# Will this change to a Trainium2 kernel pass its check?

The kernel runs 3 model parts in a row (lintf, moonenc, read2) on the 8 cores of one Trainium2 chip. It is written with Tile and Bass and kept as a source tree under src/, which a build step joins into one file. The check builds it, runs it in the instruction-level simulator with the race detector on, and compares the outputs with a reference. The source before the change passes.

## The change

~~~diff
--- a/src/moonenc/config.py
+++ b/src/moonenc/config.py
@@ -6,8 +6,9 @@
 ON_ACT = (1, 4)
 GAIN, VEC = 32, 32
 ROW = 64
-PE_A, AC_A, DV_A, PO_A = 5, 5, 12, 3
+PE_A, AC_A, DV_A, PO_A = 5, 4, 12, 3
 PE_B, AC_B, DV_B = 4, 1, 5
-PE_C, AC_C, DV_C, PO_C = 9, 8, 7, 5
-SECOND = (7, 0)
+PE_C, AC_C, DV_C, PO_C = 11, 7, 7, 5
+HALF = 208
+PROJ, SECOND = (1, 3), ((7, 4), (0, 1))
 
--- a/src/moonenc/mlp.py
+++ b/src/moonenc/mlp.py
@@ -17,14 +17,17 @@
     pool.tensor_tensor(lo[:], M.x[:], hi[:], OP.subtract).then_inc(T.poC, 1)
 def opened(K, n):
     K.pe.wait_ge(K.mm.poC, 3 + 2 * n)
-    return [(K.c.ident[: C.OWN, : C.OWN], x[:]) for x in K.m.xs[2 * n : 2 * n + 2]]
+    return [(K.c.ident[: C.OWN, : C.OWN], x) for x in K.m.xs[2 * n : 2 * n + 2]]
+def halves(K, pair):
+    return [(slice(n * C.HALF, (n + 1) * C.HALF), banks.bank(K.pairs, k)[: C.OWN, : C.HALF]) for n, k in enumerate(pair)]
 def merge(K, l, meanwhile):
     pe, act, dve, M, T = K.pe, K.act, K.dve, K.m, K.mm
     pe0, ac0, dv0 = l * C.PE_C, l * C.AC_C, l * C.DV_C
-    acc = banks.bank(K.pairs, 1)[: C.OWN, : C.D]
-    if l == 0:
-        pe.wait_ge(K.lm.y, 1)
-    mm.chain(pe, acc, [(K.c.ident[: C.OWN, : C.OWN], M.x0)] if l == 0 else opened(K, 1), stop=False)
+    sums = halves(K, C.PROJ)
+    pe.wait_ge(K.lm.y, 3 if l else 1)
+    opening = opened(K, 1) if l else [(K.c.ident[: C.OWN, : C.OWN], M.x0)]
+    for at, acc in sums:
+        mm.chain(pe, acc, [(one, x[:, at]) for one, x in opening], stop=False)
     pe.wait_ge(T.land_mix[l], 16)
     x = M.mixA[:].rearrange("p s e -> p (s e)").rearrange("p (c b) -> p b c", b=4)
     for n in range(2):
@@ -40,16 +43,18 @@
     wait_load(K, f"wo{l}")
     pe.wait_ge(T.dvC, dv0 + 1)
     pe.wait_ge(T.acC, ac0 + 1)
-    mm.chain(pe, acc, [(M.mT[:, b, :], M.w["o"][:, b, :]) for b in range(C.KB)], start=False).then_inc(T.peC, 1)
-    dve.wait_ge(T.peC, pe0 + 3)
-    norm.moments(dve, M.st, acc, C.D).then_inc(T.dvC, 1)
-    act.wait_ge(T.dvC, dv0 + 2)
-    act.activation(M.x[:], acc, AF.Copy).then_inc(T.acC, 1)
+    for n, (at, acc) in enumerate(sums):
+        mm.chain(pe, acc, [(M.mT[:, b, :], M.w["o"][:, b, at]) for b in range(C.KB)], start=False).then_inc(T.peC, 1)
+        dve.wait_ge(T.peC, pe0 + 3 + n)
+        norm.moments(dve, M.st[:, n : n + 1], acc, C.HALF).then_inc(T.dvC, 1)
+        act.wait_ge(T.dvC, dv0 + 2 + n)
+        moved = act.activation(M.x[:, at], acc, AF.Copy)
+    moved.then_inc(T.acC, 1)
     meanwhile()
-    normed.rows(K, M.x[:], T.dvC, T.poC, l * C.PO_C, dv0 + 1, (T.acC, ac0 + 2))
+    normed.rows(K, M.x[:], T.dvC, T.poC, l * C.PO_C, dv0 + 2, (T.acC, ac0 + 2))
     if l == 0:
         in_two(K, 0, (T.acC, ac0 + 2))
-    normed.turned(K, M.hM, C.GAIN + 2 * l + 1, 1, T.peC, T.acC, T.dvC, pe0 + 3, ac0 + 2, dv0 + 1)
+    normed.turned(K, M.hM, C.GAIN + 2 * l + 1, 1, T.peC, T.acC, pe0 + 4, (T.dvC, dv0 + 6))
 def hidden(K, l):
     pe, act, M, T = K.pe, K.act, K.m, K.mm
     for name in (f"up{l}0", f"up{l}1", f"b_up{l}"):
@@ -59,40 +64,48 @@
     for g, count in enumerate(C.UP):
         acc = banks.bank(K.pairs, 4 + g)
         for n in range(count):
-            for b in normed.ORDER:
-                if m + n == 0:
-                    normed.wait_block(K, b, T.acC, T.dvC, l * C.AC_C + 2, l * C.DV_C + 1)
+            for b in range(C.KB):
+                if m + n == 0 and b in (0, 3):
+                    pe.wait_ge(*((T.acC, l * C.AC_C + 3) if b else (T.dvC, l * C.DV_C + 7)))
                 k = C.KP + (b == C.KB - 1)
                 w = M.up[:k, b, :].rearrange("p (c m) -> p m c", m=C.HB)[:, m + n, :]
                 out = acc[:, n * C.OWN : (n + 1) * C.OWN]
                 last = pe.matmul(out, w, M.hM[:k, b, :], start=b == 0, stop=b == 3, skip_group_check=True)
         last.then_inc(T.peC, 1)
-        act.wait_ge(T.peC, l * C.PE_C + 6 + g)
+        act.wait_ge(T.peC, l * C.PE_C + 7 + g)
         dst = M.hid[:, m : m + count, :].rearrange("p m t -> p (m t)")
         act.activation(dst, acc[:, : count * C.OWN], AF.Gelu_apprx_tanh).then_inc(T.acC, 1)
         m += count
     act.preload_act_table(AF.Exp)
 def second(K, l):
     pe, dve, M, T = K.pe, K.dve, K.m, K.mm
-    acc = banks.bank(K.pairs, C.SECOND[l])[: C.OWN, : C.D]
+    sums = halves(K, C.SECOND[l])
     row = slice(C.ROW, C.ROW + 1)
     wait_load(K, "b_dn")
-    mm.chain(pe, acc, [(K.c.ones[row, : C.OWN], K.c.rows[row, l * C.D : (l + 1) * C.D])], stop=False)
-    if l == 0:
-        mm.chain(pe, acc, opened(K, 0), start=False, stop=False)
+    pe.wait_ge(T.acC, l * C.AC_C + 4)
+    for at, acc in sums:
+        pairs = [(K.c.ones[row, : C.OWN], K.c.rows[row, l * C.D + at.start : l * C.D + at.stop])]
+        mm.chain(pe, acc, pairs + [(one, x[:, at]) for one, x in (opened(K, 0) if l == 0 else [])], stop=False)
     for n in range(2):
         wait_load(K, f"dn{l}{n}")
     m = 0
     for g, count in enumerate(C.UP):
-        pe.wait_ge(T.acC, l * C.AC_C + 5 + g)
-        last = mm.chain(pe, acc, [(M.hid[:, m + n, :], M.dn[:, m + n, :]) for n in range(count)], start=False, stop=g == 2)
+        pe.wait_ge(T.acC, l * C.AC_C + 4 + g)
+        for at, acc in sums:
+            last = mm.chain(pe, acc, [(M.hid[:, m + n, :], M.dn[:, m + n, at]) for n in range(count)], start=False, stop=g == 2)
+            if g == 2:
+                last.then_inc(T.peC, 1)
         m += count
-    last.then_inc(T.peC, 1)
-    dve.wait_ge(T.peC, l * C.PE_C + 9)
     if l:
-        dve.tensor_tensor(M.y[:], acc, M.x[:], OP.add).then_inc(T.dvC, 1)
+        for n, (at, acc) in enumerate(sums):
+            dve.wait_ge(T.peC, C.PE_C + 10 + n)
+            dve.tensor_tensor(M.y[:, at], acc, M.x[:, at], OP.add).then_inc(T.dvC, 1)
+def result(K):
+    return [(acc, (K.mm.peC, 10 + n)) for n, (_, acc) in enumerate(halves(K, C.SECOND[0]))]
 def kept(K):
-    K.act.wait_ge(K.mm.dvA, C.DV_A + 3)
-    K.act.activation(K.m.x[:], banks.bank(K.pairs, C.SECOND[0])[: C.OWN, : C.D], AF.Copy).then_inc(K.mm.acC, 1)
+    K.act.wait_ge(K.mm.dvA, C.DV_A + 4)
+    for at, acc in halves(K, C.SECOND[0]):
+        moved = K.act.activation(K.m.x[:, at], acc, AF.Copy)
+    moved.then_inc(K.mm.acC, 1)
     in_two(K, 1, (K.mm.acC, C.AC_C), (K.lm.out_b, 16 * 2))
 
--- a/src/moonenc/normed.py
+++ b/src/moonenc/normed.py
@@ -13,40 +13,42 @@
     dve.wait_ge(*ready)
     dve.wait_ge(po, po0 + 1)
     norm.center(dve, M.xh[:], x, M.mv[:, 0:1], M.rstd[:]).then_inc(dv, 1)
-def centered(K, x, dv, po, dv0, moved=None):
-    dve, pool, M = K.dve, K.pool, K.m
-    mean, var = M.mv[:, 0:1], M.mv[:, 1:2]
-    norm.moments(dve, M.st, x, C.D).then_inc(dv, 1)
+def centered(K, parts, dv, po, dv0, moved=None):
+    dve, act, pool, M = K.dve, K.act, K.pool, K.m
+    mean, var, two = M.mv[:, 0:1], M.mv[:, 1:2], len(parts) > 1
+    for n, (x, ready) in enumerate(parts):
+        dve.wait_ge(*ready)
+        last = norm.moments(dve, M.st[:, n : n + 1], x, x.shape[-1])
+    last.then_inc(dv, 1)
     dve.wait_ge(dv, dv0 + 1)
-    dve.bn_aggr(M.mv[:], M.st[:]).then_inc(dv, 1)
+    dve.bn_aggr(M.mv[:], M.st[:, : len(parts)]).then_inc(dv, 1)
     dve.wait_ge(dv, dv0 + 2)
+    x, width = parts[0][0], parts[0][0].shape[-1]
     if moved:
         moved(dv, dv0 + 1)
         dve.wait_ge(K.lm.y, 1)
         x = M.x0
-    dve.tensor_scalar(M.xh[:], x, mean, None, OP.subtract).then_inc(dv, 1)
+    if two:
+        dve.tensor_scalar(M.nmean[:], mean, -1.0, None, OP.mult).then_inc(dv, 1)
+        act.wait_ge(dv, dv0 + 3)
+        act.activation(M.xh[:, width:], parts[1][0], AF.Identity, bias=M.nmean[:]).then_inc(K.mm.acA, 1)
+    dve.tensor_scalar(M.xh[:, :width], x, mean, None, OP.subtract).then_inc(dv, 1)
+    if not two:
+        dve.tensor_scalar(M.nmean[:], mean, -1.0, None, OP.mult).then_inc(dv, 1)
     dve.tensor_scalar(var, var, C.EPS, None, OP.add).then_inc(dv, 1)
-    pool.wait_ge(dv, dv0 + 4)
+    pool.wait_ge(dv, dv0 + 5)
     norm.inverse(pool, M.rstd[:], var, K.c.half[: C.OWN]).then_inc(po, 1)
-def turned(K, out, gain, pair, pe, ac, dv, pe0, ac0, dv0, rows=4):
+def turned(K, out, gain, pair, pe, ac, pe0, *ready):
     x = K.m.xh[:].rearrange("p (c b) -> p b c", b=4)
-    K.pe.wait_ge(dv, dv0 + rows)
-    for n in range(2):
-        bank = banks.half(K.pairs, 2 * pair + n)
-        pairs = [(bank[: C.KP, b * C.OWN : (b + 1) * C.OWN], x[:, 2 * n + b, :]) for b in range(2)]
-        mm.turn(K.pe, K.c.ident, pairs).then_inc(pe, 1)
-    for n, engine, mark in ((0, K.dve, dv), (1, K.act, ac)):
-        bank = banks.half(K.pairs, 2 * pair + n)
-        engine.wait_ge(pe, pe0 + n + 1)
-        for b in range(2):
-            src, dst = bank[: C.KP, b * C.OWN : (b + 1) * C.OWN], out[: C.KP, 2 * n + b, :]
-            at = gain + 4 * (2 * n + b)
-            g = K.c.cols[: C.KP, at : at + 1]
-            if n == 0:
-                K.dve.tensor_scalar(dst, src, g, None, OP.mult).then_inc(mark, 1)
-            else:
-                K.act.activation(dst, src, AF.Copy, scale=g).then_inc(mark, 1)
-ORDER = (0, 2, 1, 3)
-def wait_block(K, b, ac, dv, ac0, dv0):
-    K.pe.wait_ge(dv if b < 2 else ac, dv0 + 5 + b if b < 2 else ac0 + b - 1)
+    for semaphore, count in ready:
+        K.pe.wait_ge(semaphore, count)
+    most, last = (banks.half(K.pairs, 2 * pair + n)[: C.KP] for n in range(2))
+    mm.turn(K.pe, K.c.ident, [(most[:, b * C.OWN : (b + 1) * C.OWN], x[:, b, :]) for b in range(3)]).then_inc(pe, 1)
+    mm.turn(K.pe, K.c.ident, [(last[:, : C.OWN], x[:, 3, :])]).then_inc(pe, 1)
+    g = K.c.cols[: C.KP, gain : gain + 16].rearrange("p (b f) -> p b f", f=4)[:, :, 0:1]
+    K.dve.wait_ge(pe, pe0 + 1)
+    src = most[:, : 3 * C.OWN].rearrange("p (b t) -> p b t", b=3)
+    K.dve.tensor_tensor(out[: C.KP, :3, :], src, g[:, :3].to_broadcast([C.KP, 3, C.OWN]), OP.mult).then_inc(ready[0][0], 1)
+    K.act.wait_ge(pe, pe0 + 2)
+    K.act.activation(out[: C.KP, 3, :], last[:, : C.OWN], AF.Copy, scale=K.c.cols[: C.KP, gain + 12 : gain + 13]).then_inc(ac, 1)
 
--- a/src/moonenc/plan.py
+++ b/src/moonenc/plan.py
@@ -31,7 +31,8 @@
         self.mT = z.put("mT", [KP, KB, OWN], BF)
         self.hid = z.put("hid", [P, HB, OWN], BF)
         self.y = z.put("y", [OWN, D], BF)
-        self.st = z.put("st", [OWN, 1, 6], F32)
+        self.st = z.put("st", [OWN, 2, 6], F32)
+        self.nmean = z.put("nmean", [OWN, 1], F32)
         self.mv = z.put("mv", [OWN, 2], F32)
         self.rstd = z.put("rstd", [OWN, 1], F32)
         self.rq = z.put("rq", [OWN, 1], F32)
--- a/src/moonenc/program.py
+++ b/src/moonenc/program.py
@@ -23,22 +23,22 @@
     fill.wait_all(K, K.pe, WINDOWS["part"].stop)
     for l in range(2):
         if l == 0:
-            K.dve.wait_ge(K.lm.sm, 1)
             x, moved = lintf_mlp.result(K)
-            normed.centered(K, x, T.dvA, T.poA, 0, moved)
+            normed.centered(K, [(x, (K.lm.sm, 1))], T.dvA, T.poA, 0, moved)
         else:
-            normed.centered(K, banks.bank(K.pairs, C.SECOND[0])[: C.OWN, : C.D], T.dvA, T.poA, C.DV_A)
+            normed.centered(K, mlp.result(K), T.dvA, T.poA, C.DV_A)
         project.scaled(K, l)
         if l == 0:
             late.window(K, LC.LATE_WINDOWS[0])
             spin(4, 2)
         else:
             fill.turns(K, WINDOWS["norm1"])
-            spin(4, 1)
-        normed.turned(K, M.hT, C.GAIN + 2 * l, 0, T.peA, T.acA, T.dvA, l * C.PE_A, l * C.AC_A, l * C.DV_A, rows=3)
+            spin(2, 1)
+        ready = [(T.dvA, 3)] if l == 0 else [(T.dvA, C.DV_A + 4), (T.acA, C.AC_A + 1)]
+        normed.turned(K, M.hT, C.GAIN + 2 * l, 0, T.peA, T.acA, l * C.PE_A, *ready)
         if l:
             mlp.kept(K)
-        spin(4, 2)
+        spin(2 if l else 4, 2)
         project.sums(K, l)
         project.turn_by_position(K, l)
         if l == 0:
@@ -63,7 +63,7 @@
         else:
             late.total(K, 1)
             fill.window(K, WINDOWS["mix1"])
-            mlp.merge(K, l, lambda: (fill.turns(K, WINDOWS["second1"]), spin(5, 3), K.pe.wait_ge(K.lm.y, 3)))
+            mlp.merge(K, l, lambda: (fill.turns(K, WINDOWS["second1"]), spin(5, 3)))
             fill.out(K, WINDOWS["second1"], "act")
             fill.out(K, WINDOWS["second1"], "dve")
             fill.wait_all(K, K.pe, WINDOWS["mix1"].stop)
--- a/src/moonenc/project.py
+++ b/src/moonenc/project.py
@@ -2,7 +2,6 @@
 from src.common.names import AF, OP
 from src.common.stream import RING
 from src.moonenc import config as C
-from src.moonenc import normed
 from src.order import N
 def tables(K):
     pool, c, M = K.pool, K.c, K.mm
@@ -10,6 +9,8 @@
         pool.wait_ge(K.ring[N["m." + n] % RING], 16 * (N["m." + n] // RING + 1))
     pool.tensor_scalar(c.turn[:, 0], c.turn_raw[:], C.SCALE, None, OP.mult).then_inc(M.vec, 1)
     pool.tensor_copy(c.turn[:, 1], c.turn_raw[:]).then_inc(M.vec, 1)
+def base_ac(l):
+    return l * (C.AC_A + 1)
 def scaled(K, l):
     pool, M, po, base = K.pool, K.m, K.mm.poA, l * C.PO_A
     pool.wait_ge(po, base + 1)
@@ -22,14 +23,16 @@
         load = N[f"m.w{name}{l}"]
         pe.wait_ge(K.ring[load % RING], 16 * (load // RING + 1))
         out = banks.bank(K.pairs, 2 + n)[: C.OWN, : C.D]
-        for b in normed.ORDER:
-            if n == 0:
-                normed.wait_block(K, b, T.acA, T.dvA, l * C.AC_A, l * C.DV_A)
+        if l and name == "v":
+            pe.wait_ge(T.acC, C.AC_C)
+        for b in range(C.KB):
+            if n == 0 and b in (0, 3):
+                pe.wait_ge(*((T.acA, base_ac(l) + 1) if b else (T.dvA, l * C.DV_A + 6)))
             last = pe.matmul(out, M.hT[:, b, :], M.w[name][:, b, :], start=b == 0, stop=b == 3)
         last.then_inc(T.peA, 1)
 def turn_by_position(K, l):
     act, dve, pool, M, T = K.act, K.dve, K.pool, K.m, K.mm
-    pe0, ac0, dv0 = l * C.PE_A, l * C.AC_A, l * C.DV_A
+    pe0, ac0, dv0 = l * C.PE_A, base_ac(l), l * C.DV_A
     qk = K.pairs[1][: C.OWN, :, : C.D].rearrange("p t (h e) -> p t h e", e=C.E)
     for e in (act, dve):
         e.wait_ge(T.poA, (l + 1) * C.PO_A)
@@ -40,13 +43,13 @@
     act.wait_ge(T.peA, pe0 + 5)
     act.activation(M.qkv[:, :, 2, :], v, AF.Copy, scale=M.rstd[:]).then_inc(T.acA, 1)
     out = getattr(T, f"out_qkv{l}")
-    pool.wait_ge(T.acA, ac0 + 5)
+    pool.wait_ge(T.acA, ac0 + 4)
     exchange.scatter(pool, M.qkvA[:, :, 104:], M.qkv[:, :, 2, :], T.land_v[l], out, "R (i r) S c -> S (R r) i c", r=16)
     src = qk[:, :, :, :32].rearrange("p t h (m two) -> p two t h m", two=2)
     dst = M.qkv[:, :, 0:2, :32].rearrange("p h t (m two) -> p two t h m", two=2)
     for t in range(2):
         cos, sin = (M.turn[:, t, n, :].unsqueeze(1).to_broadcast([C.OWN, 8, 16]) for n in range(2))
-        dve.wait_ge(T.acA, ac0 + 3 + t)
+        dve.wait_ge(T.acA, ac0 + 2 + t)
         for n, (part, table) in enumerate(((0, cos), (1, sin), (1, cos), (0, sin))):
             product = dve.tensor_tensor(M.tmp[:, n, t], src[:, part, t], table, OP.mult)
             if t:
--- a/src/read2/mlp.py
+++ b/src/read2/mlp.py
@@ -23,8 +23,11 @@
 def enter(K):
     dve, pool, R, T = K.dve, K.pool, K.r, K.rm
     wait_load(K, dve, "g_m")
-    dve.tensor_tensor(R.h1[:, : C.WIDE], R.y, R.gain[:, 0, : C.WIDE], OP.mult)
-    dve.tensor_tensor(R.h1[:, C.WIDE :], R.y[:, : C.EXTRA], R.gain[:, 0, C.WIDE :], OP.mult).then_inc(T.dv, 1)
+    for n, parts in enumerate((((0, 208, 0), (C.WIDE, C.D, 0)), ((208, C.WIDE, 208),))):
+        dve.wait_ge(K.mm.dvC, 15 + n)
+        for a, b, first in parts:
+            last = dve.tensor_tensor(R.h1[:, a:b], R.y[:, first : first + b - a], R.gain[:, 0, a:b], OP.mult)
+    last.then_inc(T.dv, 1)
     pool.wait_ge(T.dv, 1)
     exchange.gather(pool, R.h1A[:], R.h1[:], T.land_h1, T.sent, "R r c -> S (R r) c")
     inverse_rms(K, R.y, R.y[:, : C.EXTRA], 1)
--- a/src/read2/program.py
+++ b/src/read2/program.py
@@ -4,7 +4,6 @@
 def enter(K):
     def spin(count, bank=3):
         warm.spin(K.pe, K.c.ident, banks.bank(K.pairs, bank), count)
-    K.dve.wait_ge(K.mm.dvC, 15)
     mlp.enter(K)
     fill.window(K, WINDOWS["h1"])
     spin(3)
~~~

## Review

The printed change splits the layer sums into halves of 208 columns and renumbers the counts of peC, acC, acA and dvC. Which files does src/ hold, so that every reader and writer of the altered semaphores can be located?

~~~text
$ wc -l src/*
    1 src/NAME
  206 src/build.py
   24 src/common/arena.py
    7 src/common/banks.py
   35 src/common/consts.py
    6 src/common/exchange.py
    4 src/common/gaps.py
   10 src/common/mm.py
    9 src/common/names.py
   13 src/common/norm.py
    5 src/common/softmax.py
   13 src/common/stream.py
   12 src/common/vectors.py
    6 src/common/warm.py
   12 src/lintf/config.py
   43 src/lintf/late.py
   32 src/lintf/loads.py
   89 src/lintf/merge.py
   94 src/lintf/mix.py
   78 src/lintf/mlp.py
   75 src/lintf/norm1.py
   53 src/lintf/plan.py
   98 src/lintf/program.py
   80 src/lintf/project.py
   12 src/main.py
  103 src/moonenc/attend.py
   12 src/moonenc/config.py
   24 src/moonenc/loads.py
   97 src/moonenc/mlp.py
   51 src/moonenc/normed.py
   51 src/moonenc/plan.py
   72 src/moonenc/program.py
   59 src/moonenc/project.py
   17 src/order.py
   43 src/read2/combine.py
   24 src/read2/config.py
   46 src/read2/fill.py
   16 src/read2/loads.py
  107 src/read2/mlp.py
   61 src/read2/plan.py
   23 src/read2/program.py
  124 src/read2/readout.py
   80 src/schedule.py
 2027 total
~~~

The listing shows src/moonenc/mlp.py at 97 lines, holding the merge and second stages. What do merge and hidden of src/moonenc/mlp.py increment and wait for before the change, so that the new counts can be laid against it?

~~~text
$ cat -n src/moonenc/mlp.py | sed -n '1,78p'
1	from src.common import banks, mm, norm, warm
2	from src.common.names import AF, OP, P
3	from src.common.stream import RING
4	from src.moonenc import config as C
5	from src.moonenc import normed
6	from src.order import N
7	def wait_load(K, name):
8	    n = N["m." + name]
9	    K.pe.wait_ge(K.ring[n % RING], 16 * (n // RING + 1))
10	def in_two(K, n, *ready):
11	    pool, M, T = K.pool, K.m, K.mm
12	    hi, lo = M.xs[2 * n : 2 * n + 2]
13	    for semaphore, count in ready:
14	        pool.wait_ge(semaphore, count)
15	    pool.tensor_copy(hi[:], M.x[:]).then_inc(T.poC, 1)
16	    pool.wait_ge(T.poC, 2 + 2 * n)
17	    pool.tensor_tensor(lo[:], M.x[:], hi[:], OP.subtract).then_inc(T.poC, 1)
18	def opened(K, n):
19	    K.pe.wait_ge(K.mm.poC, 3 + 2 * n)
20	    return [(K.c.ident[: C.OWN, : C.OWN], x[:]) for x in K.m.xs[2 * n : 2 * n + 2]]
21	def merge(K, l, meanwhile):
22	    pe, act, dve, M, T = K.pe, K.act, K.dve, K.m, K.mm
23	    pe0, ac0, dv0 = l * C.PE_C, l * C.AC_C, l * C.DV_C
24	    acc = banks.bank(K.pairs, 1)[: C.OWN, : C.D]
25	    if l == 0:
26	        pe.wait_ge(K.lm.y, 1)
27	    mm.chain(pe, acc, [(K.c.ident[: C.OWN, : C.OWN], M.x0)] if l == 0 else opened(K, 1), stop=False)
28	    pe.wait_ge(T.land_mix[l], 16)
29	    x = M.mixA[:].rearrange("p s e -> p (s e)").rearrange("p (c b) -> p b c", b=4)
30	    for n in range(2):
31	        out = banks.half(K.pairs, 6 * n)
32	        mm.turn(pe, K.c.ident, [(out[: C.KP, b * C.OWN : (b + 1) * C.OWN], x[:, 2 * n + b, :]) for b in range(2)]).then_inc(T.peC, 1)
33	    for n, engine in enumerate((dve, act)):
34	        src, dst = banks.half(K.pairs, 6 * n)[: C.KP, : 2 * C.OWN], M.mT[:, 2 * n : 2 * n + 2, :].rearrange("p b t -> p (b t)")
35	        engine.wait_ge(T.peC, pe0 + n + 1)
36	        if n == 0:
37	            dve.tensor_copy(dst, src).then_inc(T.dvC, 1)
38	        else:
39	            act.activation(dst, src, AF.Copy).then_inc(T.acC, 1)
40	    wait_load(K, f"wo{l}")
41	    pe.wait_ge(T.dvC, dv0 + 1)
42	    pe.wait_ge(T.acC, ac0 + 1)
43	    mm.chain(pe, acc, [(M.mT[:, b, :], M.w["o"][:, b, :]) for b in range(C.KB)], start=False).then_inc(T.peC, 1)
44	    dve.wait_ge(T.peC, pe0 + 3)
45	    norm.moments(dve, M.st, acc, C.D).then_inc(T.dvC, 1)
46	    act.wait_ge(T.dvC, dv0 + 2)
47	    act.activation(M.x[:], acc, AF.Copy).then_inc(T.acC, 1)
48	    meanwhile()
49	    normed.rows(K, M.x[:], T.dvC, T.poC, l * C.PO_C, dv0 + 1, (T.acC, ac0 + 2))
50	    if l == 0:
51	        in_two(K, 0, (T.acC, ac0 + 2))
52	    normed.turned(K, M.hM, C.GAIN + 2 * l + 1, 1, T.peC, T.acC, T.dvC, pe0 + 3, ac0 + 2, dv0 + 1)
53	def hidden(K, l):
54	    pe, act, M, T = K.pe, K.act, K.m, K.mm
55	    for name in (f"up{l}0", f"up{l}1", f"b_up{l}"):
56	        wait_load(K, name)
57	    warm.spin(pe, K.c.ident, banks.bank(K.pairs, 6), 2)
58	    m = 0
59	    for g, count in enumerate(C.UP):
60	        acc = banks.bank(K.pairs, 4 + g)
61	        for n in range(count):
62	            for b in normed.ORDER:
63	                if m + n == 0:
64	                    normed.wait_block(K, b, T.acC, T.dvC, l * C.AC_C + 2, l * C.DV_C + 1)
65	                k = C.KP + (b == C.KB - 1)
66	                w = M.up[:k, b, :].rearrange("p (c m) -> p m c", m=C.HB)[:, m + n, :]
67	                out = acc[:, n * C.OWN : (n + 1) * C.OWN]
68	                last = pe.matmul(out, w, M.hM[:k, b, :], start=b == 0, stop=b == 3, skip_group_check=True)
69	        last.then_inc(T.peC, 1)
70	        act.wait_ge(T.peC, l * C.PE_C + 6 + g)
71	        dst = M.hid[:, m : m + count, :].rearrange("p m t -> p (m t)")
72	        act.activation(dst, acc[:, : count * C.OWN], AF.Gelu_apprx_tanh).then_inc(T.acC, 1)
73	        m += count
74	    act.preload_act_table(AF.Exp)
75	def second(K, l):
76	    pe, dve, M, T = K.pe, K.dve, K.m, K.mm
77	    acc = banks.bank(K.pairs, C.SECOND[l])[: C.OWN, : C.D]
78	    row = slice(C.ROW, C.ROW + 1)
~~~

The listing shows src/moonenc/program.py at 72 lines, which calls the altered stages in order. In what order do norm, turned, kept, sums, turn_by_position, merge, hidden and second stand for both layers, and what fill windows stand between them?

~~~text
$ cat -n src/moonenc/program.py | sed -n '1,72p'
1	from src.common import banks, warm
2	from src.lintf import config as LC
3	from src.lintf import late
4	from src.lintf import mlp as lintf_mlp
5	from src.moonenc import attend, mlp, normed, project
6	from src.moonenc import config as C
7	from src.read2 import fill
8	from src.read2.config import WINDOWS
9	def prepare(K):
10	    K.pool.memset(K.m.hM[96:, 3, :], 1.0).then_inc(K.mm.vec, 1)
11	    for n, t in enumerate((K.m.qT, K.m.kT)):
12	        K.pool.wait_ge(K.mm.vec, 3 + n)
13	        K.pool.memset(t[:], 0.0).then_inc(K.mm.vec, 1)
14	def run(K):
15	    M, T = K.m, K.mm
16	    def spin(bank, count):
17	        warm.spin(K.pe, K.c.ident, banks.bank(K.pairs, bank), count)
18	    for n, sends in (("ready", 1), ("mix", 1), ("h", 4), ("p", 4)):
19	        K.pool.wait_ge(getattr(K.lm, "out_" + n), 16 * sends)
20	    K.pool.sem_inc(T.vec, 1)
21	    for e in (K.pe, K.act, K.dve):
22	        e.wait_ge(T.vec, 6)
23	    fill.wait_all(K, K.pe, WINDOWS["part"].stop)
24	    for l in range(2):
25	        if l == 0:
26	            K.dve.wait_ge(K.lm.sm, 1)
27	            x, moved = lintf_mlp.result(K)
28	            normed.centered(K, x, T.dvA, T.poA, 0, moved)
29	        else:
30	            normed.centered(K, banks.bank(K.pairs, C.SECOND[0])[: C.OWN, : C.D], T.dvA, T.poA, C.DV_A)
31	        project.scaled(K, l)
32	        if l == 0:
33	            late.window(K, LC.LATE_WINDOWS[0])
34	            spin(4, 2)
35	        else:
36	            fill.turns(K, WINDOWS["norm1"])
37	            spin(4, 1)
38	        normed.turned(K, M.hT, C.GAIN + 2 * l, 0, T.peA, T.acA, T.dvA, l * C.PE_A, l * C.AC_A, l * C.DV_A, rows=3)
39	        if l:
40	            mlp.kept(K)
41	        spin(4, 2)
42	        project.sums(K, l)
43	        project.turn_by_position(K, l)
44	        if l == 0:
45	            late.window(K, LC.LATE_WINDOWS[1])
46	            fill.window(K, WINDOWS["qkv0"])
47	            late.send(K, 0)
48	            late.wait_all(K, K.pe, LC.LATE_WINDOWS[1].stop)
49	            fill.wait_all(K, K.pe, WINDOWS["qkv0"].stop)
50	        else:
51	            fill.free(K)
52	            fill.out(K, WINDOWS["norm1"], "dve")
53	            K.pe.wait_ge(T.acC, C.AC_C)
54	            fill.window(K, WINDOWS["qkv1"])
55	            fill.wait_all(K, K.pe, WINDOWS["qkv1"].stop)
56	        attend.run(K, l)
57	        if l == 0:
58	            late.window(K, LC.LATE_WINDOWS[2])
59	            fill.window(K, WINDOWS["mix0"])
60	            mlp.merge(K, l, lambda: (late.window(K, LC.LATE_WINDOWS[3]), spin(0, 5), fill.wait_all(K, K.pe, WINDOWS["mix0"].stop)))
61	            late.send(K, 1)
62	            late.wait_all(K, K.pe, 12)
63	        else:
64	            late.total(K, 1)
65	            fill.window(K, WINDOWS["mix1"])
66	            mlp.merge(K, l, lambda: (fill.turns(K, WINDOWS["second1"]), spin(5, 3), K.pe.wait_ge(K.lm.y, 3)))
67	            fill.out(K, WINDOWS["second1"], "act")
68	            fill.out(K, WINDOWS["second1"], "dve")
69	            fill.wait_all(K, K.pe, WINDOWS["mix1"].stop)
70	        mlp.hidden(K, l)
71	        fill.wait_all(K, K.pe, WINDOWS["second1" if l else "mix0"].stop)
72	        mlp.second(K, l)
~~~

The listing shows src/moonenc/project.py at 59 lines, where the change alters waits on acA and dvA. Which instructions increment acA, dvA, peA and poA there, and which banks does each touch?

~~~text
$ cat -n src/moonenc/project.py | sed -n '1,59p'
1	from src.common import banks, exchange
2	from src.common.names import AF, OP
3	from src.common.stream import RING
4	from src.moonenc import config as C
5	from src.moonenc import normed
6	from src.order import N
7	def tables(K):
8	    pool, c, M = K.pool, K.c, K.mm
9	    for n in ("cos", "sin"):
10	        pool.wait_ge(K.ring[N["m." + n] % RING], 16 * (N["m." + n] // RING + 1))
11	    pool.tensor_scalar(c.turn[:, 0], c.turn_raw[:], C.SCALE, None, OP.mult).then_inc(M.vec, 1)
12	    pool.tensor_copy(c.turn[:, 1], c.turn_raw[:]).then_inc(M.vec, 1)
13	def scaled(K, l):
14	    pool, M, po, base = K.pool, K.m, K.mm.poA, l * C.PO_A
15	    pool.wait_ge(po, base + 1)
16	    pool.wait_ge(K.mm.vec, 2)
17	    pool.tensor_scalar(M.turn[:], K.c.turn[:], M.rstd[:], None, OP.mult).then_inc(po, 1)
18	    pool.tensor_scalar(M.rq[:], M.rstd[:], C.SCALE, None, OP.mult).then_inc(po, 1)
19	def sums(K, l):
20	    pe, M, T = K.pe, K.m, K.mm
21	    for n, name in enumerate("qkv"):
22	        load = N[f"m.w{name}{l}"]
23	        pe.wait_ge(K.ring[load % RING], 16 * (load // RING + 1))
24	        out = banks.bank(K.pairs, 2 + n)[: C.OWN, : C.D]
25	        for b in normed.ORDER:
26	            if n == 0:
27	                normed.wait_block(K, b, T.acA, T.dvA, l * C.AC_A, l * C.DV_A)
28	            last = pe.matmul(out, M.hT[:, b, :], M.w[name][:, b, :], start=b == 0, stop=b == 3)
29	        last.then_inc(T.peA, 1)
30	def turn_by_position(K, l):
31	    act, dve, pool, M, T = K.act, K.dve, K.pool, K.m, K.mm
32	    pe0, ac0, dv0 = l * C.PE_A, l * C.AC_A, l * C.DV_A
33	    qk = K.pairs[1][: C.OWN, :, : C.D].rearrange("p t (h e) -> p t h e", e=C.E)
34	    for e in (act, dve):
35	        e.wait_ge(T.poA, (l + 1) * C.PO_A)
36	    for n, factor in enumerate((M.rq, M.rstd)):
37	        act.wait_ge(T.peA, pe0 + 3 + n)
38	        act.activation(M.qkv[:, :, n, 32:], qk[:, n, :, 32:], AF.Copy, scale=factor[:]).then_inc(T.acA, 1)
39	    v = banks.bank(K.pairs, 4)[: C.OWN, : C.D].rearrange("p (h e) -> p h e", e=C.E)
40	    act.wait_ge(T.peA, pe0 + 5)
41	    act.activation(M.qkv[:, :, 2, :], v, AF.Copy, scale=M.rstd[:]).then_inc(T.acA, 1)
42	    out = getattr(T, f"out_qkv{l}")
43	    pool.wait_ge(T.acA, ac0 + 5)
44	    exchange.scatter(pool, M.qkvA[:, :, 104:], M.qkv[:, :, 2, :], T.land_v[l], out, "R (i r) S c -> S (R r) i c", r=16)
45	    src = qk[:, :, :, :32].rearrange("p t h (m two) -> p two t h m", two=2)
46	    dst = M.qkv[:, :, 0:2, :32].rearrange("p h t (m two) -> p two t h m", two=2)
47	    for t in range(2):
48	        cos, sin = (M.turn[:, t, n, :].unsqueeze(1).to_broadcast([C.OWN, 8, 16]) for n in range(2))
49	        dve.wait_ge(T.acA, ac0 + 3 + t)
50	        for n, (part, table) in enumerate(((0, cos), (1, sin), (1, cos), (0, sin))):
51	            product = dve.tensor_tensor(M.tmp[:, n, t], src[:, part, t], table, OP.mult)
52	            if t:
53	                product.then_inc(T.dvA, 1)
54	    for n, op in enumerate((OP.subtract, OP.add)):
55	        dve.wait_ge(T.dvA, dv0 + 8 + 2 * n)
56	        dve.tensor_tensor(dst[:, n], M.tmp[:, 2 * n], M.tmp[:, 2 * n + 1], op).then_inc(T.dvA, 1)
57	    pool.wait_ge(T.dvA, dv0 + 12)
58	    src = M.qkv[:, :, 0:2, :].rearrange("p h t e -> p h (t e)")
59	    exchange.scatter(pool, M.qkvA[:, :, :104], src, T.land_qkv[l], out, "R (i r) S c -> S (R r) i c", r=16)
~~~

The listing shows src/moonenc/normed.py at 51 lines, and the change rewrites its centered and turned functions. What do rows and the old centered and turned increment, line by line, so that the totals per layer can be counted?

~~~text
$ cat -n src/moonenc/normed.py | sed -n '1,51p'
1	from src.common import banks, mm, norm
2	from src.common.names import AF, OP
3	from src.moonenc import config as C
4	def rows(K, x, dv, po, po0, dv0, ready):
5	    dve, pool, M = K.dve, K.pool, K.m
6	    var = M.mv[:, 1:2]
7	    dve.wait_ge(dv, dv0 + 1)
8	    dve.bn_aggr(M.mv[:], M.st[:]).then_inc(dv, 1)
9	    dve.wait_ge(dv, dv0 + 2)
10	    dve.tensor_scalar(var, var, C.EPS, None, OP.add).then_inc(dv, 1)
11	    pool.wait_ge(dv, dv0 + 3)
12	    norm.inverse(pool, M.rstd[:], var, K.c.half[: C.OWN]).then_inc(po, 1)
13	    dve.wait_ge(*ready)
14	    dve.wait_ge(po, po0 + 1)
15	    norm.center(dve, M.xh[:], x, M.mv[:, 0:1], M.rstd[:]).then_inc(dv, 1)
16	def centered(K, x, dv, po, dv0, moved=None):
17	    dve, pool, M = K.dve, K.pool, K.m
18	    mean, var = M.mv[:, 0:1], M.mv[:, 1:2]
19	    norm.moments(dve, M.st, x, C.D).then_inc(dv, 1)
20	    dve.wait_ge(dv, dv0 + 1)
21	    dve.bn_aggr(M.mv[:], M.st[:]).then_inc(dv, 1)
22	    dve.wait_ge(dv, dv0 + 2)
23	    if moved:
24	        moved(dv, dv0 + 1)
25	        dve.wait_ge(K.lm.y, 1)
26	        x = M.x0
27	    dve.tensor_scalar(M.xh[:], x, mean, None, OP.subtract).then_inc(dv, 1)
28	    dve.tensor_scalar(var, var, C.EPS, None, OP.add).then_inc(dv, 1)
29	    pool.wait_ge(dv, dv0 + 4)
30	    norm.inverse(pool, M.rstd[:], var, K.c.half[: C.OWN]).then_inc(po, 1)
31	def turned(K, out, gain, pair, pe, ac, dv, pe0, ac0, dv0, rows=4):
32	    x = K.m.xh[:].rearrange("p (c b) -> p b c", b=4)
33	    K.pe.wait_ge(dv, dv0 + rows)
34	    for n in range(2):
35	        bank = banks.half(K.pairs, 2 * pair + n)
36	        pairs = [(bank[: C.KP, b * C.OWN : (b + 1) * C.OWN], x[:, 2 * n + b, :]) for b in range(2)]
37	        mm.turn(K.pe, K.c.ident, pairs).then_inc(pe, 1)
38	    for n, engine, mark in ((0, K.dve, dv), (1, K.act, ac)):
39	        bank = banks.half(K.pairs, 2 * pair + n)
40	        engine.wait_ge(pe, pe0 + n + 1)
41	        for b in range(2):
42	            src, dst = bank[: C.KP, b * C.OWN : (b + 1) * C.OWN], out[: C.KP, 2 * n + b, :]
43	            at = gain + 4 * (2 * n + b)
44	            g = K.c.cols[: C.KP, at : at + 1]
45	            if n == 0:
46	                K.dve.tensor_scalar(dst, src, g, None, OP.mult).then_inc(mark, 1)
47	            else:
48	                K.act.activation(dst, src, AF.Copy, scale=g).then_inc(mark, 1)
49	ORDER = (0, 2, 1, 3)
50	def wait_block(K, b, ac, dv, ac0, dv0):
51	    K.pe.wait_ge(dv if b < 2 else ac, dv0 + 5 + b if b < 2 else ac0 + b - 1)
~~~

The late windows stand between the altered ones in src/moonenc/program.py lines 33, 45, 58 and 60. From where do the late windows of src/lintf/late.py take the banks that they write and read?

~~~text
$ cat -n src/lintf/late.py | sed -n '1,43p'
1	from src.common import banks, exchange, gaps, mm
2	from src.common.names import AF, OP, P
3	from src.lintf import config as C
4	def columns(n):
5	    return slice(C.NEXT + C.LATE_N * n, C.NEXT + C.LATE_N * (n + 1))
6	def window(K, units):
7	    pe, act, dve, L, M = K.pe, K.act, K.dve, K.l, K.lm
8	    for u in units:
9	        i, at = u // 2, columns(u % 2)
10	        for w in gaps.before(C.LATE, u):
11	            by = C.LATE[w][1]
12	            pe.wait_ge(M.bd if by == "dve" else M.ba, gaps.count(C.LATE, w + 1, by))
13	        acc = banks.bank(K.pairs, C.LATE[u][0])[:, : C.LATE_N]
14	        mm.chain(pe, acc, [(L.hid[:, m, i * P : (i + 1) * P], L.wd[:, m, at]) for m in range(4)]).then_inc(M.bp, 1)
15	        if C.LATE[u][1] == "dve":
16	            dve.wait_ge(M.bp, u + 1)
17	            dve.tensor_copy(L.part[:, i, at], acc).then_inc(M.bd, 1)
18	        else:
19	            act.wait_ge(M.bp, u + 1)
20	            act.activation(L.part[:, i, at], acc, AF.Copy).then_inc(M.ba, 1)
21	def send(K, half):
22	    pool, L, M = K.pool, K.l, K.lm
23	    pool.wait_ge(K.mm.land_qkv0, 16)
24	    pool.wait_ge(M.bd, gaps.count(C.LATE, 6 * half + 6, "dve"))
25	    pool.wait_ge(M.ba, gaps.count(C.LATE, 6 * half + 6, "act"))
26	    tiles, at = slice(3 * half, 3 * half + 3), slice(C.NEXT, C.D)
27	    mark = M.land_b1 if half else M.land_b0
28	    exchange.scatter(pool, L.got[:, tiles, at], L.part[:, tiles, at], mark, M.out_b, "R (S r) i c -> S (R r) i c", r=16)
29	def total(K, pair):
30	    pe, dve, L, M, c = K.pe, K.dve, K.l, K.lm, K.c
31	    pe.wait_ge(M.land_b0, 16)
32	    pe.wait_ge(M.land_b1, 16)
33	    row = slice(C.ROW_D, C.ROW_D + 1)
34	    for n in range(2):
35	        at = columns(n)
36	        pairs = [(c.ones[row, :96], c.rows[row, at])] + [(c.pick[:, 80 - 16 * i : 176 - 16 * i], L.got[:, i, at]) for i in range(6)]
37	        acc = banks.bank(K.pairs, 2 * pair + n)[:96, : C.LATE_N]
38	        mm.chain(pe, acc, pairs).then_inc(M.bs, 1)
39	        dve.wait_ge(M.bs, n + 1)
40	        dve.tensor_tensor(L.y[:, at], acc, L.x2[:, at], OP.add).then_inc(M.y, 1)
41	def wait_all(K, engine, units):
42	    engine.wait_ge(K.lm.bd, gaps.count(C.LATE, units, "dve"))
43	    engine.wait_ge(K.lm.ba, gaps.count(C.LATE, units, "act"))
~~~

The change in src/moonenc/config.py leaves D unshown; HALF is 208. What are D, OWN, KP, KB, UP, HB and the counts set to in the unaltered config?

~~~text
$ grep -rnE . src/moonenc/config.py
1:D, HEADS, E, TILES, OWN, EPS = 416, 8, 52, 6, 96, 1e-5
2:KB, KP, HB = 4, 104, 13
3:HID = 1664
4:SCALE = 0.138675049
5:UP = (5, 5, 3)
6:ON_ACT = (1, 4)
7:GAIN, VEC = 32, 32
8:ROW = 64
9:PE_A, AC_A, DV_A, PO_A = 5, 5, 12, 3
10:PE_B, AC_B, DV_B = 4, 1, 5
11:PE_C, AC_C, DV_C, PO_C = 9, 8, 7, 5
12:SECOND = (7, 0)
~~~

UP is (5, 5, 3), KB 4 and PE_C was 9; src/order.py is left alone by the change. Which gates stand in the whole order?

~~~text
$ cat -n src/order.py | sed -n '1,17p'
1	EARLY = ("l.g_a", "l.b_a", "l.g_m", "l.b_m", "l.b_mup", "m.g_a0", "m.g_m0", "m.g_a1", "m.g_m1")
2	FIRST = (
3	    "l.x0", "l.x1", "l.x2", "l.x3", "l.b_k", "l.b_q", "l.wk", "l.wq", "l.x4", "l.b_v", "l.wv", "l.x5",
4	    "l.b_o", "l.wo0", "l.wo1", "l.wu0", "l.wu1", "l.wd", "l.b_mdown", "m.b_dn",
5	)
6	OWN = ("l.xo", "m.cos", "m.sin")
7	REST = (
8	    ("lm", "land_mix", 16), ("lm", "out_mix", 16), "m.up00", "m.up01", "m.b_up0",
9	    ("lm", "land_h3", 16), ("lm", "out_h", 64), "r.tab0", "m.wq0", "m.wk0", "m.wv0",
10	    ("lm", "land_p3", 16), ("lm", "out_p", 64), "m.wo0", "r.tab1",
11	    ("mm", "land_qkv0", 16), ("mm", "out_qkv0", 32), "m.dn00", "m.dn01", "m.wq1", "m.wk1", "m.wv1",
12	    ("mm", "land_mix0", 16), ("mm", "out_mix0", 16), "r.tab2", "r.tab3",
13	    ("mm", "peC", 3), "m.wo1", ("mm", "peC", 8), "m.up10", "m.up11", "m.b_up1",
14	    ("mm", "land_qkv1", 16), ("mm", "out_qkv1", 32), "m.dn10", "m.dn11", "r.g_m", "r.g_out", "r.tab4",
15	    ("mm", "land_mix1", 16), ("mm", "out_mix1", 16), "r.gate", "r.up", "r.wd", "r.tab5",
16	)
17	N = {name: n for n, name in enumerate(EARLY + FIRST + OWN + tuple(x for x in REST if isinstance(x, str)))}
~~~

The gates of src/order.py hold back loads such as m.wo1 until a count of peC; the stream helper likely turns them into waits. Which engine waits for each gate in src/common/stream.py, and does anything else hold back the load that follows?

~~~text
$ cat -n src/common/stream.py | sed -n '1,13p'
1	RING = 16
2	def ring(tc):
3	    return [tc.alloc_semaphore(f"load{k}") for k in range(RING)]
4	def run(queue, K, names, numbers, loads):
5	    for name in names:
6	        if not isinstance(name, str):
7	            marks, semaphore, count = name
8	            queue.wait_ge(getattr(getattr(K, marks), semaphore), count)
9	            continue
10	        n = numbers[name]
11	        if n >= RING:
12	            queue.wait_ge(K.ring[n % RING], 16 * (n // RING))
13	        queue.dma_start(*loads[name]).then_inc(K.ring[n % RING], 16)
~~~

stream.run makes the queue wait only for the gate and an older ring slot: m.wo1 follows peC 3, m.up10 peC 8, yet the change makes 3 and 8 earlier products. Each m load of src/order.py is described in src/moonenc/loads.py. Which tile does m.wo1 write, and which m.up10, m.up11 and m.b_up1?

~~~text
$ cat -n src/moonenc/loads.py | sed -n '1,24p'
1	import concourse.bass as bass
2	from src.moonenc import config as C
3	def own(c, ins, pid):
4	    out = {}
5	    for n, name in enumerate(("cos", "sin")):
6	        rows = ins[name].rearrange("(i s r) c -> s i r c", s=8, r=16)[bass.ds(pid, 1)]
7	        out["m." + name] = c.turn_raw[:, n, :], rows.rearrange("s i r c -> (s i) r c")
8	    return out
9	def loads(M, c, ins):
10	    by_dim = "(p b) c -> p b c"
11	    out = {"m.b_dn": (c.rows[C.ROW : C.ROW + 1, : 2 * C.D], ins["b_down"][:, :].rearrange("l c -> (l c)")[None, :])}
12	    for l in range(2):
13	        for k, n in enumerate(("g_a", "g_m")):
14	            row = C.VEC + 2 * l + k
15	            out[f"m.{n}{l}"] = c.vec[row : row + 1, : C.D], ins[n][l : l + 1, :]
16	        for n in "qkvo":
17	            out[f"m.w{n}{l}"] = M.w[n][:], ins["w_" + n][l].rearrange(by_dim, b=4)
18	        up, dn = ins["w_up"][l].rearrange(by_dim, b=4), ins["w_down"][l].rearrange(by_dim, b=C.HB)
19	        for n in range(2):
20	            cols, rows = slice(n * C.HID // 2, (n + 1) * C.HID // 2), slice(7 * n, 7 + 6 * n)
21	            out[f"m.up{l}{n}"] = M.up[: C.KP, :, cols], up[:, :, cols]
22	            out[f"m.dn{l}{n}"] = M.dn[:, rows, :], dn[:, rows, :]
23	        out[f"m.b_up{l}"] = M.up[C.KP : C.KP + 1, 3, :], ins["b_up"][l : l + 1, :]
24	    return out
~~~

merge now holds bank 3 as well as bank 1, in layer 0 beside late windows whose banks come from LATE; second of layer 0 takes banks 7 and 4 after the last of these windows (program.py lines 60, 62 and 72). Which banks does src/lintf/config.py give LATE and LATE_WINDOWS?

~~~text
$ grep -rnE . src/lintf/config.py
1:D, TILES, KB, EPS = 1024, 6, 8, 1e-5
2:HALF = 384
3:OWN = 96
4:PIECES = ((0, 1), (1, 1), (2, 2), (4, 2))
5:SENDS = ((0, 2), (2, 2), (4, 1), (5, 1))
6:NEXT, LATE_N = 416, 304
7:LATE = ((5, "act"), (7, "act"), (6, "act"), (5, "act"), (7, "dve"), (6, "act"), (5, "dve"), (7, "dve"), (4, "act"), (5, "dve"), (7, "act"), (6, "act"))
8:LATE_WINDOWS = (range(0, 3), range(3, 7), range(7, 10), range(10, 12))
9:G_A, B_A, G_M, B_M = ([4 * j + v for j in range(8)] for v in range(4))
10:B_UP = 48
11:VEC, VEC_UP = 0, 64
12:ROW_O, ROW_D, ROW_QK = 0, 32, 96
~~~

LATE windows avoid banks 1 and 3. Two gates in src/order.py would release early if peC keeps 3 and 8. Does any other line in src/ make SP wait after the second half of wo0?

~~~text
$ grep -rnE 'K\.sp\b|sp\.wait|peC' src
src/schedule.py:33:    stream.run(K.sp, K, order.FIRST, order.N, loads)
src/schedule.py:34:    pid = K.sp.partition_id()
src/schedule.py:36:    stream.run(K.sp, K, order.OWN + order.REST, order.N, loads)
src/schedule.py:41:    K.sp.wait_ge(K.rm.land_y0, 16)
src/schedule.py:42:    K.sp.wait_ge(K.rm.land_y1, 16)
src/schedule.py:43:    K.sp.sem_inc(K.gone, 1)
src/schedule.py:74:        K.sp.wait_ge(K.rm.land_fin, 16)
src/schedule.py:75:        K.sp.sem_inc(K.gone2, 1)
src/order.py:13:    ("mm", "peC", 3), "m.wo1", ("mm", "peC", 8), "m.up10", "m.up11", "m.b_up1",
src/moonenc/mlp.py:32:        mm.turn(pe, K.c.ident, [(out[: C.KP, b * C.OWN : (b + 1) * C.OWN], x[:, 2 * n + b, :]) for b in range(2)]).then_inc(T.peC, 1)
src/moonenc/mlp.py:35:        engine.wait_ge(T.peC, pe0 + n + 1)
src/moonenc/mlp.py:43:    mm.chain(pe, acc, [(M.mT[:, b, :], M.w["o"][:, b, :]) for b in range(C.KB)], start=False).then_inc(T.peC, 1)
src/moonenc/mlp.py:44:    dve.wait_ge(T.peC, pe0 + 3)
src/moonenc/mlp.py:52:    normed.turned(K, M.hM, C.GAIN + 2 * l + 1, 1, T.peC, T.acC, T.dvC, pe0 + 3, ac0 + 2, dv0 + 1)
src/moonenc/mlp.py:69:        last.then_inc(T.peC, 1)
src/moonenc/mlp.py:70:        act.wait_ge(T.peC, l * C.PE_C + 6 + g)
src/moonenc/mlp.py:90:    last.then_inc(T.peC, 1)
src/moonenc/mlp.py:91:    dve.wait_ge(T.peC, l * C.PE_C + 9)
src/moonenc/plan.py:41:NAMES = ("peA", "acA", "dvA", "poA", "peB", "acB", "dvB", "sc", "mx", "ex", "tn", "evd", "eva", "va", "peC", "acC", "dvC", "poC", "vec")
src/read2/plan.py:54:NAMES = ("pe", "ac", "dv", "po", "fp", "fd", "fa", "sc", "mx", "ex", "tn", "ev", "va", "tot", "acc", "peC", "acC", "dvC", "sent")
src/read2/combine.py:24:    mm.chain(pe, out, [(R.wide[:].rearrange("p s r -> p (s r)"), one)]).then_inc(T.peC, 1)
src/read2/combine.py:25:    dve.wait_ge(T.peC, 1)
src/read2/combine.py:34:        mm.chain(pe, acc, [(R.mixer[:], R.pkA[:, at])]).then_inc(T.peC, 1)
src/read2/combine.py:36:            dve.wait_ge(T.peC, 2)
src/read2/combine.py:39:            act.wait_ge(T.peC, 3)
~~~

The grep shows no peC line there that counts halves of wo0. Which answer does the check give for the early peC gates?

## Verdict

1. The change splits the wo, down and residual sums into halves, so peC counts per layer go from 9 to 11: turns 1-2, wo halves 3-4, turned 5-6, hidden 7-9, second 10-11.
2. src/order.py line 13 still lets SP start m.wo1 at peC 3 and m.up10, m.up11, m.b_up1 at peC 8. Before, 3 was the whole wo product and 8 the last up group (mlp.py lines 43, 69). Beside the gate (stream.py line 8), line 12 adds a wait for an older ring slot (loads 32 to 35).
3. Now 3 is the first wo half. PE still reads columns 208-415 of w["o"] for half two while m.wo1 rewrites w["o"] (loads.py line 17). At 8 the third up group still reads M.up, which up10 and up11 rewrite. Nothing orders either pair; this weighs most and should fire.
4. Other counts fit: acA 4 then 5 with base_ac; acC 7; dvA 12 then 18 at the last gain; dvC 7, y at 15 and 16; kept at acC 7 guards bank 4 for v.
5. Banks: merge 1 and 3 follow lm.y 1 in layer 0 and lm.y 3 in layer 1; second 7 and 4 follow acC 4 and wait_all 12; the LATE table avoids live halves.
6. Open: whether the detector needs overlap in simulated time was not read; a race is likely reported even so.

Forecast: data race.

## The check

~~~text
tile_stack_lintf_moonenc_read2.py: 41 modules, 1885 lines
E   concourse.bass_interp.WorkerRaceCondition: Worker process crashed during simulation: 1 (exit code 1), 2 (exit code 1), 3 (exit code 1), 4 (exit code 1), 5 (exit code 1), 6 (exit code 1), 7 (exit code 1), 8 (exit code 1)
E   Worker 1 raised bass_rust.RaceCondition: Single-core race (core 0)
E   WRITE(timed_kernel/m_wo_143) without proper synchronization with prior op READ(timed_kernel/m_wo_143) which is PE instruction #686, but this WRITE is only synchronized with PE instructions through #685. The current op is SDMA packets on HWDGE queue of SP (qSPDynamicHW) engines 0,1,2,3,4,5,6,7,8,9,10,11,12 (#39 on engine 0).
E   Prior Instruction I-1677 :  PE Matmult out=[dt.float32@pair1_set+512:[[1024, 96], [1, 208]]] in=[dt.bfloat16@timed_kernel/m_wo_143_set+208:[[1664, 104], [1, 208]], dt.bfloat16@timed_kernel/m_mT_163_set:[[384, 104], [1, 96]]] start_tensor_calc=False stop_tensor_calc=False tile_size=(128, 128) tile_position=(0, 0)  layer=timed_kernel
E   Current Instruction I-313 :  SP DMACopy wait:S[load0]>=48 out=[dt.bfloat16@timed_kernel/m_wo_143_set:[[1664, 104], [1, 1664]]] in=[dt.bfloat16@moonenc_w_o_set+173056:[[1664, 104], [1, 1664]]] queue=qSPDynamicHW mode=Copy oob_is_err=True cce_op=AluOpType.bypass single_packet=False ant_dge_precooked=True  update:S[load0]+=16 layer=timed_kernel
E   Prior READ AP: PhysicalAccessPattern(ap=[[1664, 104], [1, 208]], offset=208, dtype=dt.bfloat16, dynamic_ap_info=None, memref='timed_kernel/m_wo_143', memsetref='timed_kernel/m_wo_143_set', shape_register=None, bass_ap=None)
E   Current WRITE AP: PhysicalAccessPattern(ap=[[1664, 104], [1, 1664]], offset=0, dtype=dt.bfloat16, dynamic_ap_info=None, memref='timed_kernel/m_wo_143', memsetref='timed_kernel/m_wo_143_set', shape_register=None, bass_ap=None)
E   Shadow view of prior READ:1187
E   Shadow view of current WRITE:889
E   Prior Instruction Traceback:
E     File "test_sim_stack_lintf_moonenc_read2.py", line 1161, in test_tile_stack_lintf_moonenc_read2
E       _rtest()
E     File "test_sim_stack_lintf_moonenc_read2.py", line 867, in test_tile_stack_lintf_moonenc_read2
E       _ret = tile_stack_lintf_moonenc_read2_kernel(tc, ins, outs)
E     File "src/main.py:12, in tile_stack_lintf_moonenc_read2_kernel
E       schedule__run(tc, ins, outs)
E     File "src/schedule.py:64, in schedule__run
E       moonenc_program__run(K)
E     File "src/moonenc/program.py:60, in moonenc_program__run
E       moonenc_mlp__merge(K, l, lambda: (lintf_late__window(K, lintf_config__LATE_WINDOWS[3]), spin(0, 5), read2_fill__wait_all(K, K.pe, read2_config__WINDOWS["mix0"].stop)))
E     File "src/moonenc/mlp.py:47, in moonenc_mlp__merge
E       common_mm__chain(pe, acc, [(M.mT[:, b, :], M.w["o"][:, b, at]) for b in range(moonenc_config__KB)], start=False).then_inc(T.peC, 1)
E     File "src/common/mm.py:4, in common_mm__chain
E       last = pe.matmul(out, lhsT, rhs, start=start and n == 0, stop=stop and n == len(pairs) - 1, skip_group_check=True)
E   Current Instruction Traceback:
E     File "test_sim_stack_lintf_moonenc_read2.py", line 1161, in test_tile_stack_lintf_moonenc_read2
E       _rtest()
E     File "test_sim_stack_lintf_moonenc_read2.py", line 867, in test_tile_stack_lintf_moonenc_read2
E       _ret = tile_stack_lintf_moonenc_read2_kernel(tc, ins, outs)
E     File "src/main.py:12, in tile_stack_lintf_moonenc_read2_kernel
E       schedule__run(tc, ins, outs)
E     File "src/schedule.py:62, in schedule__run
E       schedule__weights(K)
E     File "src/schedule.py:36, in schedule__weights
E       common_stream__run(K.sp, K, order__OWN + order__REST, order__N, loads)
E     File "src/common/stream.py:13, in common_stream__run
E       queue.dma_start(*loads[name]).then_inc(K.ring[n % common_stream__RING], 16)
E   caused by RuntimeError: in instruction I-313: OpDebugInfo(OpDebugInfoData { op_name: None, tensorizer_id: None, filename: Some("tile_stack_lintf_moonenc_read2.py"), lineno: Some(341), bass_funcname: Some("common_stream__run"), kernel_name: Some("test_tile_stack_lintf_moonenc_read2:timed_kernel"), 
E   (The other workers' errors are in this exception's `raised`, and on stderr.)
1 failed
~~~

## Finding the cause

The check reports a race on m_wo: PE instruction 686 at mlp.py line 47 reads columns from 208 while SP loads m.wo1, as traced for gate peC 3. Do the two renumbered gates of order.py line 13 make the changed kernel pass?

The message names the write of m_wo by the SP load at stream.py line 13 against the PE read at mlp.py line 47, columns 208 onward into bank 3 (pair1 plus 512), that is the second half of the wo0 product. The load is synchronized with PE only through #685. The gate in src/order.py line 13 is still peC 3. Before, the count after two turns and the whole product was 3; the loop added to merge increments once per half, so 3 is the end of the first half and 4 the end of the second. The gate peC 8 before m.up10, m.up11 and m.b_up1 is early by the same shift: hidden ends at 9, being 2 turns, 2 halves, 2 turned and 3 groups. Splitting the product set this off.

~~~diff
--- a/src/order.py
+++ b/src/order.py
@@ -10,7 +10,7 @@
     ("lm", "land_p3", 16), ("lm", "out_p", 64), "m.wo0", "r.tab1",
     ("mm", "land_qkv0", 16), ("mm", "out_qkv0", 32), "m.dn00", "m.dn01", "m.wq1", "m.wk1", "m.wv1",
     ("mm", "land_mix0", 16), ("mm", "out_mix0", 16), "r.tab2", "r.tab3",
-    ("mm", "peC", 3), "m.wo1", ("mm", "peC", 8), "m.up10", "m.up11", "m.b_up1",
+    ("mm", "peC", 4), "m.wo1", ("mm", "peC", 9), "m.up10", "m.up11", "m.b_up1",
     ("mm", "land_qkv1", 16), ("mm", "out_qkv1", 32), "m.dn10", "m.dn11", "r.g_m", "r.g_out", "r.tab4",
     ("mm", "land_mix1", 16), ("mm", "out_mix1", 16), "r.gate", "r.up", "r.wd", "r.tab5",
 )
~~~

The kernel likely passes: m.wo1 then starts after both halves of the wo0 product and the up loads after the third hidden group. The other counts and banks were followed and fit; the two-part statistics were not seen to run, so a leftover fault would likely lie there.

~~~text
tile_stack_lintf_moonenc_read2.py: 41 modules, 1885 lines
Relative error of output 0 in the simulator: 3.094e-03
Relative error of output 1 in the simulator: 3.564e-03
Relative error of output 2 in the simulator: 9.168e-03
1 passed
~~~

## Why

The change splits the wo product in merge of src/moonenc/mlp.py into two halves, each incrementing peC. In layer 0, peC 3 therefore marks the end of the first half, while src/order.py still let SP load m.wo1 at peC 3. The check reported a RaceCondition: the SP write of m_wo was synchronized with PE only through #685, while PE #686 read that tile from column 208. The last up group likewise moved from peC 8 to 9, leaving the gate before m.up10 early. One patch raised the gates to 4 and 9, and the kernel passed; the runs do not isolate the second gate. Before the change and in the version that passed, the m.wo1 gate named the count at which the whole wo0 product ended; in the failing version, the end of its first half.

Read before the verdict: src/moonenc/mlp.py:1-78, src/moonenc/program.py:1-72, src/moonenc/project.py:1-59, src/moonenc/normed.py:1-51, src/lintf/late.py:1-43, src/order.py:1-17, src/common/stream.py:1-13, src/moonenc/loads.py:1-24.
